# Will this change to a Trainium2 kernel pass its check?

The kernel runs 3 model parts in a row (internlm, longf, tinymoe) on the 8 cores of one Trainium2 chip. It is written with Tile and Bass and kept as a source tree under src/, which a build step joins into one file. The check builds it, runs it in the instruction-level simulator with the race detector on, and compares the outputs with a reference. The source before the change passes.

## The change

~~~diff
--- a/src/common/program.py
+++ b/src/common/program.py
@@ -13,7 +13,7 @@
         self.flips = Banks(self.arena, [0, 1])
         self.spread = Banks(self.arena, [2, 3, 4, 5])
         self.pairs = Banks(self.arena, [2, 3])
-        self.wide = Banks(self.arena, [2, 3, 4, 5], width=2)
+        self.wide = Banks(self.arena, [4, 5, 0, 1], width=2)
         self.turns = Banks(self.arena, [5, 4])
         self.mixes = Banks(self.arena, [5])
         self.heads = Banks(self.arena, [7, 6])
--- a/src/common/softmax.py
+++ b/src/common/softmax.py
@@ -3,7 +3,10 @@
     for n, score in enumerate(scores):
         low, bias, total = (small[:, m, n : n + 1] for m in range(3))
         nc.vector.reduce_max(low, score, axis=FREE, negate=True)
-        nc.vector.tensor_single_scalar(bias, low, scale, ALU.mult)
+        if scale == 1.0:
+            bias = low
+        else:
+            nc.vector.tensor_single_scalar(bias, low, scale, ALU.mult)
         nc.scalar.activation(weights[n], score, FN.Exp, bias=bias, scale=scale, accum_out=total)
 def normalize(nc, weights, small):
     for n, tile in enumerate(weights):
--- a/src/longf/attention.py
+++ b/src/longf/attention.py
@@ -3,7 +3,7 @@
 from src.common.pe import chain, flip
 from src.common.softmax import softmax
 from src.common.types import BF16, CORES, F32, P
-from src.longf.config import HEAD, HEADS, NEAR, NEAR_TILES, SCALE, TILES
+from src.longf.config import HEAD, HEADS, NEAR, NEAR_TILES, TILES
 @dataclass(frozen=True)
 class Group:
     queries: slice
@@ -23,18 +23,17 @@
     out = k.scores.take("score2", [group.count, width], F32)
     mine = slice(h * HEAD, (h + 1) * HEAD)
     keys = plan.qkT[mine, 1, group.keys[0] * P : (group.keys[-1] + 1) * P]
-    k.nc.tensor.matmul(out[:], lhsT=plan.qkT[mine, 0, group.queries], rhs=keys, start=True, stop=False)
-    adds = masks(k, plan, group)
-    for last, (at, mask) in enumerate(adds, 1):
-        pair = (k.consts.ident[: group.count, : group.count], mask[:])
-        chain(k.nc, out[:, at : at + mask.shape[-1]], [pair], start=False, stop=last == len(adds))
+    for n, (at, mask) in enumerate(masks(k, plan, group)):
+        lhsT = k.consts.ident[: group.count, : group.count]
+        k.nc.tensor.matmul(out[:, at : at + mask.shape[-1]], lhsT=lhsT, rhs=mask[:], start=n == 0, stop=False, skip_group_check=True)
+    k.nc.tensor.matmul(out[:], lhsT=plan.qkT[mine, 0, group.queries], rhs=keys, start=False, stop=True, skip_group_check=True)
     return out
 def score_heads(k, plan, group):
     plan.scored[group] = [score(k, plan, group, h)[:] for h in range(HEADS)]
 def soften(k, plan, group):
     tiles = plan.weighted[group] = [plan.weights.take() for _ in range(HEADS)]
     flat = [t[: group.count].rearrange("t j r -> t (j r)")[:, : len(group.keys) * P] for t in tiles]
-    softmax(k.nc, flat, plan.scored[group], SCALE, plan.small.take()[: group.count])
+    softmax(k.nc, flat, plan.scored[group], 1.0, plan.small.take()[: group.count])
 def weigh(k, plan, group):
     score_heads(k, plan, group)
     soften(k, plan, group)
@@ -50,9 +49,8 @@
 def mix_values(k, plan, group, out):
     sums = k.sums.take("mix2", [P, group.count], F32)
     for h in range(HEADS):
-        at = 2 * HEADS * HEAD + h * HEAD
         turned = plan.weighted[group][h]
-        pairs = [(plan.qkv[:, key, at : at + HEAD], turned[:, n, : group.count]) for n, key in enumerate(group.keys)]
+        pairs = [(plan.v[:, key, h * HEAD : (h + 1) * HEAD], turned[:, n, : group.count]) for n, key in enumerate(group.keys)]
         chain(k.nc, sums[h * HEAD : (h + 1) * HEAD, :], pairs)
     copy(k.nc, "act", out, sums[:] if group.count == NEAR else sums[:].rearrange("e (s t) -> e s t", s=CORES))
 def owned(plan, j):
--- a/src/longf/near.py
+++ b/src/longf/near.py
@@ -65,9 +65,10 @@
         wide_chain(k, plan.near_down, pairs, False, True, [h])
         copy(k.nc, engine, part[:, HALVES[h]], plan.near_down[h][:])
     rows.scatter(link, plan.near_parts[:], part[:])
-def sum_parts(k, link, plan):
-    out = half_tiles(k, "near_sum", NEAR_OWN)
-    wide_chain(k, out, [(plan.near_owners[:], plan.near_parts[:])], True, True)
-    norm_rows(k, plan, plan.near_rows[:], out)
+def sum_parts(k, plan):
+    plan.near_sums = half_tiles(k, "near_sum", NEAR_OWN)
+    wide_chain(k, plan.near_sums, [(plan.near_owners[:], plan.near_parts[:])], True, True)
+def norm_sums(k, link, plan):
+    norm_rows(k, plan, plan.near_rows[:], plan.near_sums)
     rows.gather(link, plan.near_out_rows[:], plan.near_rows[:])
 
--- a/src/longf/plan.py
+++ b/src/longf/plan.py
@@ -1,7 +1,7 @@
 from src.common.arena import D
 from src.common.memory import BIASES, EARLY, GATHERED, LATE, WEIGHTS2, WORK, WORK_END, X_OWN, Y_ALL
 from src.common.types import BF16, CORES, F32, P
-from src.longf.config import HALF, HEADS, HIDDEN_STEPS, NEAR, NEAR_OWN, NEAR_TILES, OWN, QKV, ROWS, STEPS, TILES, TOKENS, WIDTH
+from src.longf.config import HALF, HEAD, HEADS, HIDDEN_STEPS, NEAR, NEAR_OWN, NEAR_TILES, OWN, QKV, ROWS, STEPS, TILES, TOKENS, WIDTH
 class Plan:
     def __init__(self, k):
         a = k.arena
@@ -21,7 +21,7 @@
         self.weights = s.ring("weights2", [P, 3, P], BF16, 4, "attn2-crit2")
         self.weightsT = s.ring("weights2T", [P, 3, P], BF16, 4, "attn2-crit2")
         self.small = s.ring("small2", [P, 4, HEADS], F32, 4, "attn2-crit2")
-        self.qkv = s.take("qkv2", [P, TILES, QKV], BF16, "attn2-crit2")
+        self.v = s.take("v2", [P, TILES, HEADS * HEAD], BF16, "attn2-crit2")
         self.qkT = s.take("qk2T", [P, 2, TOKENS], BF16, "attn2-crit2")
         self.near_mask = s.take("near_mask", [NEAR, NEAR_TILES * P], BF16, "attn2-crit2")
         s = k.area(WORK, WORK_END - 1760)
@@ -48,7 +48,7 @@
         s = k.area(D + 1536, D + 3520)
         self.norms = s.take("norms", [P, 2, HALF], BF16, "attn2-ffn2")
         self.params = s.take("params", [P, 2 * STEPS + 1, 8], F32, "attn2-ffn2")
-        s = k.area(WORK_END - 1760, WORK_END - 128)
+        s = k.area(WORK_END - 1760, WORK_END - 160)
         self.scratch = s.ring("scratch2", [P, 24], F32, 2, "crit2-ffn2")
     def _own(self, k):
         s = k.area(X_OWN, Y_ALL)
--- a/src/longf/qkv.py
+++ b/src/longf/qkv.py
@@ -1,15 +1,23 @@
 from src.common.evac import copy
-from src.common.pe import chain, flip
-from src.common.types import BF16, F32, P
-from src.longf.config import HEAD, HEADS, QKV, ROW_QKV, ROWS, STEPS
+from src.common.pe import chain
+from src.common.types import F32, P
+from src.longf.config import HEAD, HEADS, ROW_QKV, ROWS, SCALE, STEPS
 WIDE = HEADS * HEAD
-def project(k, plan, j):
-    out = k.sums.take("qkv2", [P, QKV], F32)
-    bias = (k.consts.row(ROW_QKV, ROWS, P), plan.rows[:, 0:QKV])
-    chain(k.nc, out[:], [bias, *((plan.flipped[j][:, s, :], plan.w_qkv[:, s, :]) for s in range(STEPS))])
-    copy(k.nc, "act", plan.qkv[:, j, :], out[:])
-def flip_heads(k, plan, j):
-    bank = k.flips.take("flip", [P, 2, P], BF16)
-    flip(k.nc, bank, [plan.qkv[:, j, n * WIDE : (n + 1) * WIDE] for n in range(2)], k.consts.ident)
-    copy(k.nc, "dve", plan.qkT[:, :, j * P : (j + 1) * P], bank[:])
+QUERY, KEY, VALUE = range(3)
+def columns(which):
+    return slice(which * WIDE, (which + 1) * WIDE)
+def project(k, plan, j, *parts):
+    out, ones = k.sums.take("qkv2", [P, len(parts), P], F32), k.consts.row(ROW_QKV, ROWS, P)
+    for n, which in enumerate(parts):
+        bias, w = plan.rows[:, columns(which)], plan.w_qkv[:, :, columns(which)]
+        steps = [(plan.flipped[j][:, s, :], w[:, s, :]) for s in range(STEPS)]
+        pairs = [(ones, bias), *steps] if which == VALUE else [(bias, ones), *((w, xT) for xT, w in steps)]
+        chain(k.nc, out[:, n, :], pairs)
+    for n, which in enumerate(parts):
+        if which == VALUE:
+            copy(k.nc, "act", plan.v[:, j, :], out[:, n, :])
+        elif which == KEY:
+            copy(k.nc, "dve", plan.qkT[:, KEY, j * P : (j + 1) * P], out[:, n, :])
+        else:
+            k.nc.scalar.mul(plan.qkT[:, QUERY, j * P : (j + 1) * P], out[:, n, :], SCALE)
 
--- a/src/longf/tokens.py
+++ b/src/longf/tokens.py
@@ -6,7 +6,9 @@
     return before.y_near[FIRST_TILE + j][:]
 def flip_tokens(k, plan, before, j):
     plan.flipped[j] = plan.xT.take() if j < TILES - 1 else plan.last_xT
-    bank = k.flips.take("flip", [P, STEPS, P], BF16)
-    flip(k.nc, bank, cut(rows_of(before, j)), k.consts.ident)
-    copy(k.nc, "act" if j == TILES - 1 else "dve", plan.flipped[j][:], bank[:])
+    blocks, half = cut(rows_of(before, j)), STEPS // 2
+    for h, engine in enumerate(("dve", "act")):
+        bank, mine = k.flips.take("flip", [P, half, P], BF16), slice(h * half, (h + 1) * half)
+        flip(k.nc, bank, blocks[mine], k.consts.ident)
+        copy(k.nc, engine, plan.flipped[j][:, mine, :], bank[:])
 
--- a/src/schedule.py
+++ b/src/schedule.py
@@ -111,7 +111,8 @@
             lambda: near.lift(k, p),
             lambda: near.begin_lower(k, p),
             lambda: near.lower(k, self.link, p),
-            lambda: near.sum_parts(k, self.link, p),
+            lambda: near.sum_parts(k, p),
+            lambda: near.norm_sums(k, self.link, p),
         )
         near_attention = (
             lambda: attention2.score_heads(k, p, group),
@@ -140,8 +141,7 @@
             "flip_rows": lambda: params2.flip_rows(k, p),
             "spread_norm": lambda n: own.spread_norm(k, p, n),
             "flip2": lambda j: tokens2.flip_tokens(k, p, self.one, j),
-            "project2": lambda j: qkv2.project(k, p, j),
-            "flip_heads2": lambda j: qkv2.flip_heads(k, p, j),
+            "project2": lambda j, *parts: qkv2.project(k, p, j, *parts or (qkv2.KEY, qkv2.QUERY, qkv2.VALUE)),
             "links": lambda n: (own_links, last_links)[n](),
             "load_heads": lambda: self.load(loads2.head_loads(k, p, self.pool_core)),
             "load_biases": lambda: self.load(loads2.bias_loads(k, p, self.core)),
@@ -185,8 +185,9 @@
             "load_small": lambda: self.load(loads3.small_loads(k, p)),
             "load_lift": lambda x, *which: self.load(loads3.lift_loads(k, p, x, which or (0, 1))),
             "load_lower": lambda x: self.load(loads3.lower_loads(k, p, x)),
-            "widen_gain": lambda: k.nc.scalar.copy(p.gain[:], p.gain_raw[:]),
+            "merge_gains": lambda: tokens3.merge_gains(k, p, self.two),
             "flip3": lambda: tokens3.flip_tokens(k, p, self.two),
+            "keep3": lambda: tokens3.keep_tokens(k, p, self.two),
             "scales": lambda: tokens3.scales(k, p),
             "factors": lambda: tokens3.factors(k, p),
             "lift": lift,
--- a/src/score.py
+++ b/src/score.py
@@ -43,7 +43,6 @@
 near_consts = step("near_consts")
 flip2 = step("flip2")
 project2 = step("project2")
-flip_heads2 = step("flip_heads2")
 links = step("links")
 load_own = step("load_own")
 weigh2 = step("weigh2")
@@ -66,7 +65,8 @@
 load_small = step("load_small")
 flip_rows = step("flip_rows")
 scales = step("scales")
-widen_gain = step("widen_gain")
+merge_gains = step("merge_gains")
+keep3 = step("keep3")
 flip3 = step("flip3")
 factors = step("factors")
 lift = step("lift")
@@ -87,27 +87,26 @@
     square(4, 1), add_squares(4), mix(3), q(4, 0), near_part(3), q(4, 1), raise_heads(4), turn(4),
 )
 CROSSING = (
-    near_sum(1), q(0, 0), near_sum(2), q(0, 1), raise_query(), near_sum(3), wake(16), mark_sent(1), load_lift(1, 1, after=1),
-    load_lift(0, 1),
-    flip_heads(4), score(4), flip2(0), begin_weights(4), project2(0), flip2(1), flip_heads2(0), project2(1), wake(8), flip_heads2(1), flip2(2),
-    project2(2), mark(2), hold_sends(2), heads(1), flip_heads2(2), wake(6),
+    near_sum(1), wake(10), near_sum(2), wake(10), near_sum(3), wake(10), mark_sent(1), load_lift(1, 1, after=1), load_lift(0, 1),
+    flip2(0), project2(0), flip2(1), project2(1), wake(4), flip2(2), project2(2, 1, 2), mark(2), hold_sends(2), heads(1),
 )
 LONGF = (
     near_attend(0), near_attend(1), near(0), wake(16), near_attend(2), near_attend(3), heads(2), mark_sent(3),
     load_lift(0, 0, after=3), load_lower(0), load_small(),
-    end_weights(4), flip_weights(4), flip_rows(), mix(4), wake(16),
-    near(1), near_part(4, "act", "act"), far_out(1), near(2), near(3), near(4), far_copy(1), wake(8), near(5), near(6), heads(3),
-    near_sum(4), far_out(2), wake(8),
-    near(7), heads(4), mark_sent(4), load_lift(2, 1, after=4), load_lift(2, 0), far_copy(2), turn_query(), far_out(3), far_copy(3), flip2(3),
-    project2(3), flip_query(), weigh2(0), flip_heads2(3), score(0), widen_gain(),
+    flip_heads(4), score(4), project2(2, 0), q(0, 0), begin_weights(4), q(0, 1), raise_query(), flip_rows(),
+    near(1), far_out(1), near(2), near(3), far_copy(1), near(4), wake(8), near(5), near(6), heads(3),
+    end_weights(4), far_out(2), far_copy(2), flip_weights(4), wake(8), mix(4),
+    near(7), near_part(4, "act", "act"), near(8), heads(4), mark_sent(4), load_lift(2, 1, after=4), load_lift(2, 0),
+    merge_gains(), turn_query(), far_out(3), far_copy(3), weigh2(0), flip_query(), wake(8),
 )
 TINYMOE = (
-    flip3(), begin_weights(0), weigh2(1), flip_weights2(0), lift(0, 0), mix2(0), end_weights(0), lift(0, 1), flip_weights2(1), weigh2(2),
-    flip_weights(0), lift(0, 2), mix2(1), mix(0), heads(0), weigh2(3), lift(0, 3), flip_weights2(2), far_out(4), far_copy(4), mix2(2),
-    flip_weights2(3), mix2(3), load_own(), links(0), own(0), near_part(0), load_lower(1), load_lift(3),
-    load_lower(2), lift(1, 0), scales(), lift(1, 1), far_out(0), lift(1, 2), far_copy(0), factors(), gate(0), lift(1, 3), gate(1),
-    spread_norm(0), spread_norm(1), first_sum(), lower(0), lift(2, 0), lift(2, 1), own(1), lift(2, 2), lift(2, 3), own(2), mark_sent(6),
-    load_lift(4, after=6), load_lower(3), load_lower(4), gate(2), lower(1), expert(3), own_lift(0), own_lift(1), own_lift(2),
+    flip3(), flip_weights2(0), mix2(0), lift(0, 0), keep3(), weigh2(1), lift(0, 1), near_sum(4), score(0), lift(0, 2), begin_weights(0),
+    flip_weights2(1), mix2(1), lift(0, 3), end_weights(0), scales(), lift(1, 0), flip_weights(0), factors(), lift(1, 1), mix(0), heads(0),
+    gate(0), flip2(3), far_out(4), far_copy(4), project2(3), lift(1, 2), weigh2(2), lift(1, 3), weigh2(3), gate(1), flip_weights2(2),
+    flip_weights2(3), mix2(2), mix2(3), load_own(), links(0), own(0), near_part(0), load_lower(1), load_lift(3),
+    load_lower(2), far_out(0), far_copy(0), lift(2, 0), lift(2, 1),
+    spread_norm(0), spread_norm(1), first_sum(), lower(0), lift(2, 2), lift(2, 3), own(1), gate(2), lower(1), own(2), mark_sent(6),
+    load_lift(4, after=6), load_lower(3), load_lower(4), expert(3), own_lift(0), own_lift(1), own_lift(2),
     own_lower(0), own_lower(1), own_lower(2), own(3), own_lower(3), own_lower(4), own_lower(5), own(4), links(1), send_far(),
     store_near(1, 2, 3, 4), store_far(), expert(4), own(5), lower(4), finish(0), own(6), own(7), finish(1), finish(2),
 )
--- a/src/tinymoe/experts.py
+++ b/src/tinymoe/experts.py
@@ -1,11 +1,12 @@
 from src.common.pe import chain
 from src.common.types import ALU, F32, FN, P
 from src.tinymoe.config import BANK_COLUMNS, EXPERTS, HIDDEN_STEPS, SOURCE_WIDTH, STEPS, TOKENS, WIDTH
+from src.tinymoe.tokens import ORDER
 def lift_banks(k, count=2):
     return [k.lifts.take("lift", [P, HIDDEN_STEPS, TOKENS], F32) for _ in range(count)]
 def lift_matrix(k, plan, w, bank, steps):
     for f in steps:
-        last = chain(k.nc, bank[:, f, :], [(w[:, s, f * P : (f + 1) * P], plan.hT[:, s, :]) for s in range(STEPS)])
+        last = chain(k.nc, bank[:, f, :], [(w[:, s, f * P : (f + 1) * P], plan.hT[:, s, :]) for s in ORDER])
     return last
 def lift(k, plan, x, quarter, sums):
     which, half = divmod(quarter, 2)
--- a/src/tinymoe/plan.py
+++ b/src/tinymoe/plan.py
@@ -33,9 +33,9 @@
         self.yT = d.take("yT", [P, source, TOKENS], BF16, "moe-moe2")
         self.squares = d.take("squares", [P, source, TOKENS], BF16, "moe")
         self.hidden = k.area(D, D + 1536).ring("hidden3", [P, HIDDEN_STEPS, TOKENS], BF16, 2, "moe-moe2")
-        s = k.area(WORK_END - 128, WORK_END)
+        s = k.area(WORK_END - 160, WORK_END)
         self.gain_raw = s.take("gain3", [P, STEPS // 2, 2], BF16, "attn2-moe2")
-        self.gain = s.take("gain3_wide", [P, STEPS // 2, 2], F32, "attn2-moe2")
+        self.merged = s.take("merged", [P, 2, STEPS], F32, "attn2-moe2")
         self.gates = s.take("gates", [TOKENS, EXPERTS], BF16, "attn2-moe2")
         s = k.area(D + 28_672, D + 36_864)
         self.parts = s.take("parts3", [TOKENS, CORES, COLUMNS], BF16, "ffn2-out")
--- a/src/tinymoe/tokens.py
+++ b/src/tinymoe/tokens.py
@@ -1,20 +1,31 @@
-from src.common.evac import scaled
 from src.common.norms import scale_and_shift
 from src.common.pe import chain, flip
 from src.common.types import ALU, BF16, F32, FN, P
+from src.longf.config import NORMS, ROW_NORMS
 from src.longf.params import norm_of, pair_columns
 from src.tinymoe.config import EPS, EXPERTS, SOURCE_WIDTH, STEPS, TOKENS
 SOURCE_STEPS = SOURCE_WIDTH // P
+ORDER = [n + at for n in range(SOURCE_STEPS) for at in range(0, STEPS, SOURCE_STEPS)]
+def merge_gains(k, plan, before):
+    for which in range(2):
+        row = ROW_NORMS + NORMS.index(("g_m", "b_m")[which])
+        source = before.params[:, SOURCE_STEPS : 2 * SOURCE_STEPS, row]
+        for at in range(0, STEPS, SOURCE_STEPS):
+            gain = plan.gain_raw[:].rearrange("p s b -> p (s b)")[:, at : at + SOURCE_STEPS]
+            k.nc.vector.tensor_tensor(plan.merged[:, which, at : at + SOURCE_STEPS], source, gain, ALU.mult)
 def flip_tokens(k, plan, before):
-    for b, engine in enumerate(("act", "dve")):
-        bank, mine = k.flips.take("flip", [P, SOURCE_STEPS // 2, TOKENS], BF16), range(b, SOURCE_STEPS, 2)
-        flip(k.nc, bank, [before.near_out_rows[:, pair_columns(n)] for n in mine], k.consts.ident)
-        for n in mine:
-            gain, bias = norm_of(before, "m", n, pairs=True)
-            scale_and_shift(k.nc, engine, plan.yT[:, n, :], bank[:, n // 2, :], gain, bias)
-    for n in range(STEPS):
-        engine = "act" if n % 4 == 3 else "dve"
-        scaled(k.nc, engine, plan.hT[:, n, :], plan.yT[:, n % SOURCE_STEPS, :], plan.gain[:, n // 2, n % 2 : n % 2 + 1])
+    plan.banks = []
+    for b in range(2):
+        bank = k.flips.take("flip", [P, SOURCE_STEPS // 2, TOKENS], BF16)
+        flip(k.nc, bank, [before.near_out_rows[:, pair_columns(n)] for n in range(b, SOURCE_STEPS, 2)], k.consts.ident)
+        plan.banks.append(bank)
+    for n in ORDER:
+        gain, bias = (plan.merged[:, which, n : n + 1] for which in range(2))
+        scale_and_shift(k.nc, ("dve", "act")[n % 2], plan.hT[:, n, :], plan.banks[n % 2][:, n % SOURCE_STEPS // 2, :], gain, bias)
+def keep_tokens(k, plan, before):
+    for n in range(SOURCE_STEPS):
+        gain, bias = norm_of(before, "m", n, pairs=True)
+        scale_and_shift(k.nc, ("dve", "act")[n % 2], plan.yT[:, n, :], plan.banks[n % 2][:, n // 2, :], gain, bias)
 def scales(k, plan):
     nc = k.nc
     nc.scalar.activation(plan.squares[:], plan.yT[:], FN.Square)
~~~

## Review

The diff moves the banks of the wide pool in src/common/program.py from 2 to 5 onto 4, 5, 0 and 1; the flips pool also holds banks 0 and 1. Which lines of src/ define Banks, and which tiles are taken from the wide, flips, spread, pairs, turns and mixes pools?

~~~text
$ grep -rnE 'Banks|\.(wide|flips|spread|pairs|turns|mixes|heads|sums|scores|lifts|parts)\.(take|ring)|\bk\.(wide|flips|spread|turns|mixes|lifts|sums|scores)\b' src
src/tinymoe/tokens.py:10:        bank, mine = k.flips.take("flip", [P, SOURCE_STEPS // 2, TOKENS], BF16), range(b, SOURCE_STEPS, 2)
src/tinymoe/tokens.py:21:    total = k.sums.take("squares", [TOKENS, 1], F32)
src/tinymoe/tokens.py:32:    root = k.sums.take("root", [P, TOKENS], F32)
src/tinymoe/tokens.py:35:    factor = k.sums.take("factor", [P, EXPERTS, TOKENS], F32)
src/tinymoe/experts.py:5:    return [k.lifts.take("lift", [P, HIDDEN_STEPS, TOKENS], F32) for _ in range(count)]
src/schedule.py:137:            "wake": lambda n: keep_warm(k.nc, k.flips.take("warm", [P, P], F32)[:], k.consts.ident[:], n),
src/internlm/tokens.py:11:        columns, bank = slice(n * size, (n + 1) * size), k.spread.take("gain", [P, size], F32)
src/internlm/tokens.py:34:        bank = k.flips.take("flip", [P, HALF, P], BF16)
src/internlm/output.py:21:        bank = k.flips.take("sums", [P, READ // 2], F32)[spot, :]
src/internlm/attention.py:8:    ring = (k.pairs if i else k.parts) if i < BANK_TILES else k.wide
src/internlm/attention.py:33:        bank = (k.flips if count == TILES else k.turns).take("turn", [P, count, P], BF16)
src/internlm/attention.py:38:    out = (k.sums if i == TILES - 1 else k.mixes).take("mix", [HEAD, QUERIES, P], F32)
src/internlm/qkv.py:11:    plan.projected[i] = k.heads.take("qkv", [P, QKV], F32)
src/internlm/qkv.py:42:    bank = k.flips.take("flip", [P, len(heads), P], BF16)
src/common/arena.py:49:class Banks:
src/common/program.py:1:from src.common.arena import END, SMALL, Area, Arena, Banks
src/common/program.py:13:        self.flips = Banks(self.arena, [0, 1])
src/common/program.py:14:        self.spread = Banks(self.arena, [2, 3, 4, 5])
src/common/program.py:15:        self.pairs = Banks(self.arena, [2, 3])
src/common/program.py:16:        self.wide = Banks(self.arena, [2, 3, 4, 5], width=2)
src/common/program.py:17:        self.turns = Banks(self.arena, [5, 4])
src/common/program.py:18:        self.mixes = Banks(self.arena, [5])
src/common/program.py:19:        self.heads = Banks(self.arena, [7, 6])
src/common/program.py:20:        self.parts = Banks(self.arena, [4, 5])
src/common/program.py:21:        self.far = Banks(self.arena, [6, 7])
src/common/program.py:22:        self.near = Banks(self.arena, [2, 3])
src/common/program.py:23:        self.scores = Banks(self.arena, [4, 5, 0, 1, 0, 1, 0, 1, 0, 1])
src/common/program.py:24:        self.sums = Banks(self.arena, [6, 7])
src/common/program.py:25:        self.lifts = Banks(self.arena, [2, 3, 4, 5])
src/common/program.py:26:        self.lone = Banks(self.arena, [0])
src/common/program.py:27:        self.own = Banks(self.arena, [0, 4, 5])
src/longf/params.py:8:    bank = k.flips.take("flip", [P, BLOCKS, 8], BF16)
src/longf/tokens.py:9:    bank = k.flips.take("flip", [P, STEPS, P], BF16)
src/longf/near.py:41:        bank = k.flips.take("flip", [P, STEPS // 2, NEAR], BF16)
src/longf/near.py:48:    bank = k.sums.take("near_hidden", [P, HIDDEN_STEPS, NEAR], F32)
src/longf/own.py:28:    out = k.sums.take("spread", [P, HALF], F32)
src/longf/attention.py:23:    out = k.scores.take("score2", [group.count, width], F32)
src/longf/attention.py:44:        bank = k.flips.take("flip", [P, len(group.keys), group.count], BF16)
src/longf/attention.py:51:    sums = k.sums.take("mix2", [P, group.count], F32)
src/longf/qkv.py:7:    out = k.sums.take("qkv2", [P, QKV], F32)
(41 lines in all)
~~~

The wide pool is read at src/internlm/attention.py:8, the scores pool at program.py:23 holds banks 4, 5, 0, 1, and flips and lone overlap bank 0. Banks is defined at src/common/arena.py:49. How does a Banks take choose a bank, and does each new tile wait for the previous holder of the same bank or bytes across pools?

~~~text
$ cat -n src/common/arena.py | sed -n '1,75p'
1	from math import prod
2	from src.common.types import BYTES
3	SLOT = 36_864
4	A, B, C, D = (n * SLOT for n in range(4))
5	SMALL = 4 * SLOT
6	END = 212_800
7	BANK = 2048
8	PHASES = ("load", "attn1", "proj1", "attn2", "crit2", "ffn2", "moe", "moe2", "out")
9	def size_of(shape, dtype):
10	    return -(-prod(shape[1:]) * BYTES[dtype] // 32) * 32
11	class Arena:
12	    def __init__(self, tc, stack):
13	        self.pool = stack.enter_context(tc.sbuf_pool(name="arena", bufs=1))
14	        self.banks = stack.enter_context(tc.psum_pool(name="banks", bufs=1))
15	        self.spots = []
16	        self.count = 0
17	    def fresh(self, name):
18	        self.count += 1
19	        return f"{name}_{self.count}"
20	    def claim(self, name, at, size, life):
21	        first, last = (PHASES.index(x) for x in (life.split("-") * 2)[:2])
22	        assert at % 32 == 0 and at + size <= END, (name, at, size)
23	        for other, lo, hi, since, until in self.spots:
24	            clash = at < hi and lo < at + size and first <= until and since <= last
25	            assert not clash, f"{name} and {other} share bytes"
26	        self.spots.append((name, at, at + size, first, last))
27	    def put(self, name, shape, dtype, at):
28	        label = self.fresh(name)
29	        return self.pool.tile(list(shape), dtype, name=label, tag=label, offset=at)
30	    def sbuf(self, name, shape, dtype, at, life):
31	        self.claim(name, at, size_of(shape, dtype), life)
32	        return self.put(name, shape, dtype, at)
33	    def psum(self, name, shape, dtype, bank):
34	        assert bank + -(-prod(shape[1:]) * BYTES[dtype] // BANK) <= 8, name
35	        label = self.fresh(name)
36	        return self.banks.tile(list(shape), dtype, name=label, tag=label, offset=bank * BANK)
37	class Area:
38	    def __init__(self, arena, start, end):
39	        self.arena, self.at, self.end = arena, start, end
40	    def _room(self, name, shape, dtype, count=1):
41	        at = self.at
42	        self.at += size_of(shape, dtype) * count
43	        assert self.at <= self.end, f"{name} ends at {self.at}, past {self.end}"
44	        return at
45	    def take(self, name, shape, dtype, life):
46	        return self.arena.sbuf(name, shape, dtype, self._room(name, shape, dtype), life)
47	    def ring(self, name, shape, dtype, count, life):
48	        return Ring(self.arena, name, shape, dtype, self._room(name, shape, dtype, count), count, life)
49	class Banks:
50	    def __init__(self, arena, banks, width=1):
51	        self.arena, self.places, self.turn = arena, banks[::width], 0
52	    def take(self, name, shape, dtype):
53	        bank = self.places[self.turn % len(self.places)]
54	        self.turn += 1
55	        return self.arena.psum(name, shape, dtype, bank)
56	class Ring:
57	    def __init__(self, arena, name, shape, dtype, at, count, life):
58	        self.arena, self.name, self.shape, self.dtype, self.at, self.count, self.turn = arena, name, list(shape), dtype, at, count, 0
59	        self.size = size_of(shape, dtype)
60	        arena.claim(name, at, self.size * count, life)
61	    def take(self):
62	        at = self.at + self.size * (self.turn % self.count)
63	        self.turn += 1
64	        return self.arena.put(self.name, self.shape, self.dtype, at)
~~~

Banks.take (arena.py:52-55) steps through its places in turn and puts a new tile at bank times 2048 without any claim, so an overlap of PSUM tiles is not asserted there. In the diff, keep3 reads plan.banks of flip3 after flip_weights2(0) in the score. How many flips tiles does src/longf/attention.py take around the grep hit at line 44, and on which engines are they copied?

~~~text
$ cat -n src/longf/attention.py | sed -n '1,70p'
1	from dataclasses import dataclass
2	from src.common.evac import copy
3	from src.common.pe import chain, flip
4	from src.common.softmax import softmax
5	from src.common.types import BF16, CORES, F32, P
6	from src.longf.config import HEAD, HEADS, NEAR, NEAR_TILES, SCALE, TILES
7	@dataclass(frozen=True)
8	class Group:
9	    queries: slice
10	    count: int
11	    keys: range
12	def near_group():
13	    return Group(slice(1, 2 * NEAR, 2), NEAR, range(NEAR_TILES))
14	def tile_group(j):
15	    return Group(slice(j * P, (j + 1) * P), P, range(max(0, j - 1), min(TILES, j + 2)))
16	def masks(k, plan, group):
17	    if group.count == NEAR:
18	        return [(0, plan.near_mask)]
19	    own = group.queries.start // P
20	    return [(n * P, k.consts.since if key < own else k.consts.upto) for n, key in enumerate(group.keys) if key != own]
21	def score(k, plan, group, h):
22	    width = len(group.keys) * P
23	    out = k.scores.take("score2", [group.count, width], F32)
24	    mine = slice(h * HEAD, (h + 1) * HEAD)
25	    keys = plan.qkT[mine, 1, group.keys[0] * P : (group.keys[-1] + 1) * P]
26	    k.nc.tensor.matmul(out[:], lhsT=plan.qkT[mine, 0, group.queries], rhs=keys, start=True, stop=False)
27	    adds = masks(k, plan, group)
28	    for last, (at, mask) in enumerate(adds, 1):
29	        pair = (k.consts.ident[: group.count, : group.count], mask[:])
30	        chain(k.nc, out[:, at : at + mask.shape[-1]], [pair], start=False, stop=last == len(adds))
31	    return out
32	def score_heads(k, plan, group):
33	    plan.scored[group] = [score(k, plan, group, h)[:] for h in range(HEADS)]
34	def soften(k, plan, group):
35	    tiles = plan.weighted[group] = [plan.weights.take() for _ in range(HEADS)]
36	    flat = [t[: group.count].rearrange("t j r -> t (j r)")[:, : len(group.keys) * P] for t in tiles]
37	    softmax(k.nc, flat, plan.scored[group], SCALE, plan.small.take()[: group.count])
38	def weigh(k, plan, group):
39	    score_heads(k, plan, group)
40	    soften(k, plan, group)
41	def flip_weights(k, plan, group):
42	    turned = []
43	    for h, engine in enumerate(("dve", "act")):
44	        bank = k.flips.take("flip", [P, len(group.keys), group.count], BF16)
45	        weights = plan.weighted[group][h]
46	        flip(k.nc, bank, [weights[: group.count, n, :] for n in range(len(group.keys))], k.consts.ident)
47	        turned.append(plan.weightsT.take())
48	        copy(k.nc, engine, turned[h][:, : len(group.keys), : group.count], bank[:])
49	    plan.weighted[group] = turned
50	def mix_values(k, plan, group, out):
51	    sums = k.sums.take("mix2", [P, group.count], F32)
52	    for h in range(HEADS):
53	        at = 2 * HEADS * HEAD + h * HEAD
54	        turned = plan.weighted[group][h]
55	        pairs = [(plan.qkv[:, key, at : at + HEAD], turned[:, n, : group.count]) for n, key in enumerate(group.keys)]
56	        chain(k.nc, sums[h * HEAD : (h + 1) * HEAD, :], pairs)
57	    copy(k.nc, "act", out, sums[:] if group.count == NEAR else sums[:].rearrange("e (s t) -> e s t", s=CORES))
58	def owned(plan, j):
59	    return plan.mix[:].rearrange("e (s j t) -> e s j t", s=CORES, j=TILES)[:, :, j, :]
60	def gather_near(link, plan):
61	    link.gather(plan.near_mix_all[:], plan.near_mix[:], "R e t -> S e R t")
62	def scatter_own(link, plan):
63	    link.scatter(plan.mix_all[:], plan.mix[:], "R e (S t) -> S e R t")
~~~

Banks.take rotates over its places, and arena.psum passes an explicit offset to the tile call of a pool, so the order between two tiles on one bank lies in the Tile library. Which lines of lib/concourse take the offset argument and handle overlap or release?

~~~text
$ grep -rnE 'offset: *(int|Optional)|overlap|def (release|tile|alloc_tile|add_instruction)\b|[Dd]eadlock|released' lib/concourse
(library or docs, not printed)
~~~

flip_weights takes a flips tile for each of two heads (attention.py:43-44), copied by dve and act (line 48). What do the pages of docs/ say on a tile placed at an explicit offset, its release, and an access to it after another tile took those bytes?

~~~text
$ grep -rnE 'offset=|overlapp?(ing|s)? .*tile|tile.*overlap|releas|stale|after .* is (reused|replaced|released)|[Dd]eadlock' docs
(library or docs, not printed)
~~~

The hazard of flip3 banks replaced by flip_weights2(0) before keep3 depends on how the names of the score are bound; near_sums, held over near_part(4), may have the same form. Where do half_tiles, near_part, far_out, k.near, k.far and the step flip_weights2 stand in src/?

~~~text
$ grep -rnE 'def half_tiles|half_tiles\(|k\.(near|far|lone|own)\b|\.take\("(part|near|far|gate|out|lower|own)|"(flip_weights2|near_part|far_out|mix2|keep3|flip3|near|near_sum|score|weigh2|begin_weights)"|banks\[|def (run|step|play)\b' src
src/tinymoe/plan.py:39:        self.gates = s.take("gates", [TOKENS, EXPERTS], BF16, "attn2-moe2")
src/tinymoe/plan.py:41:        self.parts = s.take("parts3", [TOKENS, CORES, COLUMNS], BF16, "ffn2-out")
src/tinymoe/pipeline.py:10:    def step(self, k, plan, x, before, sums):
src/tinymoe/pipeline.py:30:        nc.vector.tensor_tensor(gated[:], banks[0][:], root, ALU.mult).then_inc(self.scaled, 1)
src/tinymoe/pipeline.py:34:        nc.vector.tensor_tensor(lifted[:], banks[1][:], factor, ALU.mult).then_inc(self.scaled, 1)
src/score.py:6:def step(name):
src/score.py:13:score = step("score")
src/score.py:29:begin_weights = step("begin_weights")
src/score.py:32:near_part = step("near_part")
src/score.py:33:near_sum = step("near_sum")
src/score.py:35:far_out = step("far_out")
src/score.py:49:weigh2 = step("weigh2")
src/score.py:50:flip_weights2 = step("flip_weights2")
src/score.py:51:mix2 = step("mix2")
src/score.py:53:near = step("near")
src/score.py:70:flip3 = step("flip3")
src/schedule.py:38:    def play(self, steps):
src/schedule.py:82:            "begin_weights": lambda i: attention1.begin_weights(k, p, i),
src/schedule.py:85:            "score": lambda i: attention1.score_heads(k, p, i),
src/schedule.py:87:            "near_part": lambda i, *engines: output1.near_part(k, self.link, p, i, engines or ("act", "dve")),
src/schedule.py:88:            "near_sum": lambda i: output1.near_sum(k, self.link, p, i),
src/schedule.py:90:            "far_out": lambda i: output1.project_far(k, p, i),
src/schedule.py:150:            "weigh2": lambda j: attention2.weigh(k, p, tile(j)),
src/schedule.py:151:            "flip_weights2": lambda j: attention2.flip_weights(k, p, tile(j)),
src/schedule.py:152:            "mix2": lambda j: attention2.mix_values(k, p, tile(j), attention2.owned(p, j)),
src/schedule.py:154:            "near": lambda n: near_steps[n](),
src/schedule.py:168:        def step(x):
src/schedule.py:189:            "flip3": lambda: tokens3.flip_tokens(k, p, self.two),
src/schedule.py:198:def run(tc, ins, outs, stack):
src/internlm/output.py:11:        bank = (k.parts if i else k.far).take("share", [P, READ // 2], F32)
src/internlm/output.py:32:    out = plan.far_sums[i] = k.far.take("far", [P, FAR_COLUMNS], F32)
src/internlm/plan.py:36:        self.near_parts = {i: s.take("near_parts", [P, READ], BF16, "load-attn2") for i in tiles if i}
src/internlm/plan.py:37:        self.near_part = s.ring("near_part", [P, READ], BF16, 2, "attn1-attn2")
src/internlm/attention.py:9:    out = ring.take("score", [P, i + 1, P], F32)
src/common/arena.py:51:        self.arena, self.places, self.turn = arena, banks[::width], 0
src/common/consts.py:18:        self.owned = area.take("owned", [P, PAD + ROWS + PAD], BF16, "load-out")
src/longf/near.py:20:def half_tiles(k, name, count=NEAR):
src/longf/near.py:21:    return [k.near.take(name, [count, HALF], F32) for _ in range(2)]
src/longf/near.py:26:    out = plan.near_out = half_tiles(k, "near_out")
src/longf/near.py:48:    bank = k.sums.take("near_hidden", [P, HIDDEN_STEPS, NEAR], F32)
(59 lines in all)
~~~

The docs grep pointed to docs/trainium-docs/programming-models/02-tile.md lines 29-87, and the src grep shows near_sum held in k.near (near.py:20-21, banks 2 and 3) while near_part takes k.parts on banks 4, 5 (output.py:11). In 02-tile.md, what happens to a read of an older tile once a newer overlapping tile has been written, as keep3 does after flip_weights2(0)?

~~~text
$ cat -n docs/trainium-docs/programming-models/02-tile.md | sed -n '40,100p'
(library or docs, not printed)
~~~

02-tile.md line 48 answers it: the newer tile's first write waits for the last use of older tiles on its bytes, so flip_weights2(0) must wait for keep3; no stale read follows, but an engine order can block. From the hits at src/schedule.py:38: does play keep the score's order on every engine, or may Tile's scheduler move keep3 ahead?

~~~text
$ cat -n src/schedule.py | sed -n '20,76p'
20	from src.longf.plan import Plan as Plan2
21	from src.tinymoe import experts as experts3
22	from src.tinymoe import loads as loads3
23	from src.tinymoe import output as output3
24	from src.tinymoe import tokens as tokens3
25	from src.tinymoe.pipeline import Pipeline
26	from src.tinymoe.plan import Plan as Plan3
27	LATER_SENDS = 9
28	class Schedule:
29	    def __init__(self, k):
30	        self.k = k
31	        self.one, self.two, self.three = Plan1(k), Plan2(k), Plan3(k)
32	        self.links = ExitStack()
33	        self.link = self.mark = None
34	        self.steps = self.internlm() | self.longf() | self.tinymoe()
35	    def connect(self, outs, sends, stream=None, spare=0):
36	        self.links.close()
37	        self.link = self.links.enter_context(exchange(self.k.tc, outs, sends, stream, spare))
38	    def play(self, steps):
39	        for step in steps:
40	            self.mark = step.after
41	            self.steps[step.name](*step.numbers)
42	    def load(self, loads):
43	        self.k.stream.load(loads, self.mark)
44	    def begin(self):
45	        self.load(loads1.first_loads(self.k, self.one))
46	        self.core, self.pool_core = self.k.nc.sync.partition_id(), self.k.nc.gpsimd.partition_id()
47	        one, two = self.one, self.two
48	        near = [t for i in range(1, TILES1) for t in (one.near_parts[i], one.y_near[i])]
49	        arrivals = (*near, *one.mix_all, two.near_mix_all, two.near_parts, two.near_out_rows)
50	        self.connect([t[:] for t in arrivals], len(arrivals), spare=LATER_SENDS)
51	    def internlm(self):
52	        k, p = self.k, self.one
53	        def kv(i, c):
54	            if c == 0:
55	                qkv1.open_bank(k, p, i)
56	            qkv1.project(k, p, i, c, (1, 2), c == 0, (i, c) == (0, 1))
57	        def q(i, c):
58	            if (i, c) == (0, 0):
59	                qkv1.open_bank(k, p, i)
60	            qkv1.project(k, p, i, c, (0,), (i, c) == (0, 0), c == 1)
61	        return {
62	            "load_w_o": lambda: self.load(loads1.output_loads(k, p, self.core)),
63	            "load_far": lambda: self.load(loads1.far_loads(k, p, self.pool_core)),
64	            "stats": lambda i: tokens1.statistics(k, p, i, self.pool_core),
65	            "square": lambda i, half: tokens1.square_half(k, p, i, half),
66	            "add_squares": lambda i: tokens1.add_squares(k, p, i, self.pool_core),
67	            "flip": lambda i: tokens1.flip_tokens(k, p, i),
68	            "spread_gain": lambda: tokens1.spread_gain(k, p),
69	            "scale": lambda i: tokens1.scale_tokens(k, p, i),
70	            "kv": kv,
71	            "q": q,
72	            "raise_heads": lambda i: qkv1.scale_heads(k, p, i),
73	            "raise_key": lambda: qkv1.scale_heads(k, p, 0, qkv1.KEY),
74	            "raise_query": lambda: qkv1.scale_heads(k, p, 0, qkv1.QUERY),
75	            "turn": lambda i: qkv1.turn_heads(k, p, i),
76	            "turn_key": lambda: qkv1.turn_heads(k, p, 0, qkv1.KEY),
~~~

play calls each step in score order (schedule.py:38-41) but those lines do not say whether the lowered order is fixed. From the run entry at schedule.py:198: does any line of src/ set a manual schedule, a priority or a critical section?

~~~text
$ grep -rnE 'manual_schedule|priority|tile_critical|TileContext|add_manual_dep|no_dep|inorder|in_order|schedul|reorder|\bplay\(' src
src/tinymoe/pipeline.py:21:        with k.tc.tile_critical(name=f"expert_{x}", done=done):
src/main.py:2:from src.schedule import run
src/schedule.py:38:    def play(self, steps):
src/schedule.py:199:    with tc.manual_schedule():
src/schedule.py:203:            s.play(steps)
src/common/stream.py:19:            with self.tc.tile_critical(name=f"load_{self.count}", done={(sem, 16): [load.tile] for sem, load in group}):
src/common/order.py:10:        with self.tc.tile_critical(name=f"hold_{n}", done={}):
~~~

The last result shows tc.manual_schedule at schedule.py:199 with s.play(steps) at 203 below it. Under it, flip_weights2's transpose would wait for keep3 while the dve and act copies stand ahead of keep3. What do the docs say manual_schedule does to the order of instructions on one engine, and where do they describe a deadlock at compile?

~~~text
$ grep -rnE 'manual_schedule|last use|program order|Deadlock detected' docs/trainium-docs/programming-models/02-tile.md
(library or docs, not printed)
~~~

The grep pointed to 02-tile.md lines 184 and 206: in the region each listed engine, or every engine when none is listed, issues in written order, and the compile stops where an instruction waits for a pool slot that nothing but a later instruction of its own engine gives back. Around schedule.py:199, does the region list all engines, and does it cover the steps flip3 to keep3?

~~~text
$ cat -n src/schedule.py | sed -n '150,206p'
150	            "weigh2": lambda j: attention2.weigh(k, p, tile(j)),
151	            "flip_weights2": lambda j: attention2.flip_weights(k, p, tile(j)),
152	            "mix2": lambda j: attention2.mix_values(k, p, tile(j), attention2.owned(p, j)),
153	            "near_attend": lambda n: near_attention[n](),
154	            "near": lambda n: near_steps[n](),
155	            "own": lambda n: own_steps[n](),
156	            "own_lift": lambda f: own.lift(k, p, f),
157	            "own_lower": lambda s: own.lower(k, p, s),
158	        }
159	    def tinymoe(self):
160	        k, p = self.k, self.three
161	        sums, hidden = {}, {}
162	        def lift(x, *quarters):
163	            for quarter in quarters or range(4):
164	                experts3.lift(k, p, x, quarter, sums.setdefault(x, []))
165	        def gate(x):
166	            hidden[x] = experts3.gate(k, p, x, sums[x])
167	        pipeline = Pipeline(k.tc)
168	        def step(x):
169	            hidden[x] = pipeline.step(k, p, x, hidden[x - 1], self.sums)
170	        def lower(x):
171	            if x == 0:
172	                self.sums = experts3.output_banks(k)
173	            experts3.lower(k, p, x, hidden[x], self.sums)
174	        last_steps = (
175	            lambda: (output3.partial(k, p, self.sums), output3.scatter(self.link, p)),
176	            lambda: output3.finish(k, self.link, p),
177	            lambda: self.link.collect(
178	                [self.two.landed, p.landed],
179	                lambda: (own.store_output(k, self.two), output3.store(k, p)),
180	                ENGINE.SP,
181	                ENGINE.Activation,
182	            ),
183	        )
184	        return {
185	            "load_small": lambda: self.load(loads3.small_loads(k, p)),
186	            "load_lift": lambda x, *which: self.load(loads3.lift_loads(k, p, x, which or (0, 1))),
187	            "load_lower": lambda x: self.load(loads3.lower_loads(k, p, x)),
188	            "widen_gain": lambda: k.nc.scalar.copy(p.gain[:], p.gain_raw[:]),
189	            "flip3": lambda: tokens3.flip_tokens(k, p, self.two),
190	            "scales": lambda: tokens3.scales(k, p),
191	            "factors": lambda: tokens3.factors(k, p),
192	            "lift": lift,
193	            "gate": gate,
194	            "lower": lower,
195	            "expert": step,
196	            "finish": lambda n: last_steps[n](),
197	        }
198	def run(tc, ins, outs, stack):
199	    with tc.manual_schedule():
200	        s = Schedule(Program(tc, ins, outs, stack))
201	        s.begin()
202	        for steps in (score.INTERNLM, score.CROSSING, score.LONGF, score.TINYMOE):
203	            s.play(steps)
204	        s.links.close()
~~~

schedule.py:199 names no engines, so every engine keeps written order, and lines 202-203 play TINYMOE inside it: flip3, flip_weights2(0), mix2(0), lift(0, 0), keep3. From the scale_and_shift calls of keep3 and the copies at attention.py:48: which engine do the labels dve and act select in src/common, and which engine does flip write with?

~~~text
$ grep -rnE 'def (scale_and_shift|copy|scaled|flip|chain)\b|nc\.(vector|scalar|tensor)\.|engine ==|"(act|dve)"' src/common
src/common/evac.py:2:def copy(nc, engine, out, src):
src/common/evac.py:3:    if engine == "act":
src/common/evac.py:4:        nc.scalar.copy(out, src)
src/common/evac.py:6:        nc.vector.tensor_copy(out, src)
src/common/evac.py:7:def scaled(nc, engine, out, src, scale):
src/common/evac.py:8:    if engine == "act":
src/common/evac.py:9:        nc.scalar.activation(out, src, FN.Copy, scale=scale)
src/common/evac.py:11:        nc.vector.tensor_scalar_mul(out, src, scale)
src/common/consts.py:35:        self.nc.vector.reduce_max(out, blocks, axis=FREE)
src/common/pe.py:3:def chain(nc, out, pairs, start=True, stop=True):
src/common/pe.py:6:        last = nc.tensor.matmul(out, lhsT=lhsT, rhs=rhs, start=start and n == 0, stop=stop and n == len(pairs) - 1)
src/common/pe.py:8:def flip(nc, out, blocks, ident):
src/common/pe.py:10:        nc.tensor.transpose(out[: prod(block.shape[1:]), n, :], block, ident[: block.shape[0], : block.shape[0]])
src/common/pe.py:15:        nc.tensor.matmul(out, lhsT=rows[:, 0:P], rhs=rows, start=True, stop=True)
src/common/softmax.py:5:        nc.vector.reduce_max(low, score, axis=FREE, negate=True)
src/common/softmax.py:6:        nc.vector.tensor_single_scalar(bias, low, scale, ALU.mult)
src/common/softmax.py:7:        nc.scalar.activation(weights[n], score, FN.Exp, bias=bias, scale=scale, accum_out=total)
src/common/softmax.py:11:        nc.vector.reciprocal(inverse, total)
src/common/softmax.py:12:        nc.vector.tensor_scalar_mul(tile, tile, inverse)
src/common/norms.py:3:    nc.scalar.activation(junk, row, FN.Square, scale=width**-0.5, accum_out=out)
src/common/norms.py:9:        nc.vector.bn_stats(scratch[:, 6 * n : 6 * n + 6], piece)
src/common/norms.py:10:    nc.vector.bn_aggr(out, scratch[:, : 6 * len(pieces)])
src/common/norms.py:13:    nc.vector.tensor_scalar_add(safe, mine[:, 1:2], eps)
src/common/norms.py:15:    nc.vector.scalar_tensor_tensor(shift, mine[:, 0:1], -1.0, root, ALU.mult, ALU.mult)
src/common/norms.py:16:    nc.scalar.activation(outs[0], halves[0], FN.Identity, bias=shift, scale=root)
src/common/norms.py:17:    nc.vector.tensor_scalar(outs[1], halves[1], scalar1=root, scalar2=shift, op0=ALU.mult, op1=ALU.add)
src/common/norms.py:18:def scale_and_shift(nc, engine, out, src, gain, bias):
src/common/norms.py:19:    if engine == "act":
src/common/norms.py:20:        nc.scalar.activation(out, src, FN.Identity, bias=bias, scale=gain)
src/common/norms.py:22:        nc.vector.tensor_scalar(out, src, scalar1=gain, scalar2=bias, op0=ALU.mult, op1=ALU.add)
src/common/norms.py:27:    nc.vector.tensor_copy(other[0:64, :], mine[64:128, :])
src/common/norms.py:28:    nc.vector.tensor_copy(other[64:128, :], mine[0:64, :])
src/common/norms.py:29:    nc.vector.tensor_tensor(total, mine, other, ALU.add)
src/common/norms.py:30:    nc.vector.tensor_tensor(gap, mine[:, 0:1], other[:, 0:1], ALU.subtract)
src/common/norms.py:31:    nc.vector.scalar_tensor_tensor(square, gap, 0.25, gap, ALU.mult, ALU.mult)
src/common/norms.py:32:    nc.vector.scalar_tensor_tensor(var, total[:, 1:2], 0.5, square, ALU.mult, ALU.add)
src/common/norms.py:33:    nc.vector.tensor_scalar_add(var, var, eps)
src/common/norms.py:35:    nc.vector.tensor_single_scalar(mean, total[:, 0:1], 0.5, ALU.mult)
src/common/norms.py:36:    nc.vector.scalar_tensor_tensor(shift, mean, -1.0, root, ALU.mult, ALU.mult)
src/common/norms.py:37:    nc.scalar.activation(out, z, FN.Identity, bias=shift, scale=root)
(43 lines in all)
~~~

In the last lines act selects nc.scalar and dve nc.vector (evac.py:3-6, norms.py:18-22), and flip writes by nc.tensor.transpose (pe.py:10). With both copies of flip_weights2(0) ahead of keep3 on the engines keep3 needs, a cycle of waits closes. The other PSUM and SBUF hazards were only partly read. What does the check report for the changed kernel?

## Verdict

1. The change splits flip3. flip_tokens now keeps two flips tiles in plan.banks; keep_tokens reads them later. TINYMOE runs flip3, flip_weights2(0), mix2(0), lift(0, 0), keep3. Before, the same flip_tokens made every read of its banks, ahead of any later flips tile.
2. Flips rotates over banks 0 and 1 (program.py:13, arena.py:52-55). flip_weights2(0) takes two flips tiles (attention.py:43-44), so it lands on both kept banks, the first on the place of plan.banks[0].
3. Tile makes the first write of a new tile wait for the last use of earlier tiles on its bytes (02-tile.md:48). So the first transpose (pe.py:10) waits for keep3's reads of plan.banks[0], which are dve for even n.
4. schedule.py:199-203 plays everything under manual_schedule without engines, so every engine keeps written order (02-tile.md:184). The dve copy (attention.py:48, evac.py:6) stands ahead of keep3 on the vector engine and waits for that transpose. The transpose waits for keep3, behind the copy. The second head closes the same loop on the scalar engine with bank 1.
5. Stale data is excluded by that wait; the compile likely stops instead. 02-tile.md:206 tells of such a stop for a slot that the waiting instruction's own engine would free later; here the loop runs over two engines.
6. near_sums on banks 2 and 3 over near_part(4): output.py:11 takes parts, banks 4 and 5, so that take does not collide. Wide on banks 0 and 1, the reversed score accumulation and the 160-byte area stay open, with less weight.
Result: a deadlock found at build.

Forecast: deadlock.

## The check

~~~text
tile_stack_internlm_longf_tinymoe.py: 40 modules, 1604 lines
E   concourse.bass_interp.DeadlockException: Deadlock detected!
E   Tile x2_own_85_195 (needed by I-2098, InstDMACopy from src/longf/loads.py:32) is waiting for a slot of tag 'x2_own_85' (without tag= or offset=, a tile's tag is its name) of pool 'arena' (bufs=1); live tiles on the bytes of that tag's free slots: mix_all_23_133.
E   Tile flip_291_1629 (needed by I-1630, InstMatmult from src/common/pe.py:10) is waiting for a slot of tag 'flip_291' (without tag= or offset=, a tile's tag is its name) of pool 'banks' (bufs=1); live tiles on the bytes of that tag's free slots: flip_289_1609.
E   If tiles on the same bytes must be live at the same time, give one of them other bytes, for example with offset= or a larger ring window.
Core 0 deadlocked waiting for tile slot x2_own_85_195 (space=SB, bytes=98304, tag=Some("x2_own_85_arena_97")) in I-2098
Core 0 deadlocked waiting for tile slot flip_291_1629 (space=PSUM, bytes=262144, tag=Some("flip_291_banks_100")) in I-1630
(cores stuck: [0]; every core's waits and its program are in check.log)
1 failed
~~~

## Finding the cause

The message shows flip_291, from pe.py:10, waiting on the live tile flip_289, and x2_own waiting on mix_all_23. Both need the log's list of waiting instructions. Which instructions at attention.py, tokens.py, norms.py or evac.py does check.log show around I-1609 to I-1660, and what holds flip_289 and mix_all_23?

~~~text
$ grep -rnE 'flip_289|flip_290|flip_291|mix_all_23|I-16[0-5][0-9]\b.*(wait|block|stuck)' check.log
2:Core 0, ins I-1631, InstMatmult from src/common/pe.py:10 deadlocked waiting for instruction I-1630, InstMatmult from src/common/pe.py:10 to start in instruction I-1631
3:Core 0, ins I-1633, InstTensorCopy from src/common/evac.py:6 deadlocked waiting for instruction I-1631, InstMatmult from src/common/pe.py:10 to complete in instruction I-1633
4:Core 0, ins I-1633, InstTensorCopy from src/common/evac.py:6 deadlocked waiting for instruction I-1630, InstMatmult from src/common/pe.py:10 to complete in instruction I-1633
5:Core 0, ins I-1635, InstMatmult from src/common/pe.py:10 deadlocked waiting for instruction I-1631, InstMatmult from src/common/pe.py:10 to start in instruction I-1635
6:Core 0, ins I-1636, InstMatmult from src/common/pe.py:10 deadlocked waiting for instruction I-1635, InstMatmult from src/common/pe.py:10 to start in instruction I-1636
7:Core 0, ins I-1638, InstTensorCopy from src/common/evac.py:4 deadlocked waiting for instruction I-1636, InstMatmult from src/common/pe.py:10 to complete in instruction I-1638
8:Core 0, ins I-1638, InstTensorCopy from src/common/evac.py:4 deadlocked waiting for instruction I-1635, InstMatmult from src/common/pe.py:10 to complete in instruction I-1638
9:Core 0, ins I-1640, InstMatmult from src/common/pe.py:6 deadlocked waiting for instruction I-1633, InstTensorCopy from src/common/evac.py:6 to complete in instruction I-1640
10:Core 0, ins I-1640, InstMatmult from src/common/pe.py:6 deadlocked waiting for instruction I-1636, InstMatmult from src/common/pe.py:10 to start in instruction I-1640
11:Core 0, ins I-1641, InstMatmult from src/common/pe.py:6 deadlocked waiting for instruction I-1633, InstTensorCopy from src/common/evac.py:6 to complete in instruction I-1641
12:Core 0, ins I-1641, InstMatmult from src/common/pe.py:6 deadlocked waiting for instruction I-1640, InstMatmult from src/common/pe.py:6 to start in instruction I-1641
13:Core 0, ins I-1642, InstMatmult from src/common/pe.py:6 deadlocked waiting for instruction I-1638, InstTensorCopy from src/common/evac.py:4 to complete in instruction I-1642
14:Core 0, ins I-1642, InstMatmult from src/common/pe.py:6 deadlocked waiting for instruction I-1641, InstMatmult from src/common/pe.py:6 to start in instruction I-1642
15:Core 0, ins I-1643, InstMatmult from src/common/pe.py:6 deadlocked waiting for instruction I-1638, InstTensorCopy from src/common/evac.py:4 to complete in instruction I-1643
16:Core 0, ins I-1643, InstMatmult from src/common/pe.py:6 deadlocked waiting for instruction I-1641, InstMatmult from src/common/pe.py:6 to start in instruction I-1643
17:Core 0, ins I-1643, InstMatmult from src/common/pe.py:6 deadlocked waiting for instruction I-1642, InstMatmult from src/common/pe.py:6 to start in instruction I-1643
18:Core 0, ins I-1644, InstTensorCopy from src/common/evac.py:4 deadlocked waiting for instruction I-1641, InstMatmult from src/common/pe.py:6 to complete in instruction I-1644
[cut]
~~~

In check.log, lines 3 and 7 show the copies I-1633 and I-1638 waiting for PE transposes (pe.py:10). The message names flip_289 as the live tile; the printed lines name no user of mix_all_23, whose wait is likely downstream. Does the kernel pass with flip_weights2(0) ahead of flip3?

The build names flip_291, needed by I-1630 at src/common/pe.py:10, waiting for the bytes of live flip_289. The diff's TINYMOE order is flip3, flip_weights2(0), mix2(0), lift(0, 0), keep3, and keep_tokens reads the two kept flips banks that flip_tokens took. flip_weights2(0) takes two flips tiles on the same banks 0 and 1, so its transpose waits for keep3's reads. Under manual_schedule (schedule.py:199) the copies I-1633 (evac.py:6) and I-1638 (evac.py:4) stand ahead of keep3 on the vector and scalar engines, and both wait for transposes. The diff's new order in score.py set it off. Swapping the two steps frees the flips banks before flip3 takes them; mix2(0) and lift(0, 0) take from sums and lifts instead. The wait of x2_own is likely downstream.

~~~diff
--- a/src/score.py
+++ b/src/score.py
@@ -100,7 +100,7 @@
     merge_gains(), turn_query(), far_out(3), far_copy(3), weigh2(0), flip_query(), wake(8),
 )
 TINYMOE = (
-    flip3(), flip_weights2(0), mix2(0), lift(0, 0), keep3(), weigh2(1), lift(0, 1), near_sum(4), score(0), lift(0, 2), begin_weights(0),
+    flip_weights2(0), flip3(), mix2(0), lift(0, 0), keep3(), weigh2(1), lift(0, 1), near_sum(4), score(0), lift(0, 2), begin_weights(0),
     flip_weights2(1), mix2(1), lift(0, 3), end_weights(0), scales(), lift(1, 0), flip_weights(0), factors(), lift(1, 1), mix(0), heads(0),
     gate(0), flip2(3), far_out(4), far_copy(4), project2(3), lift(1, 2), weigh2(2), lift(1, 3), weigh2(3), gate(1), flip_weights2(2),
     flip_weights2(3), mix2(2), mix2(3), load_own(), links(0), own(0), near_part(0), load_lower(1), load_lift(3),
~~~

The build should order both flips tiles of flip_weights2(0) before those of flip3, and no flips tile is taken between flip3 and keep3. The deadlock should go, and the kernel likely passes; the reversed score accumulation and the wide pool on banks 4 and 0 were not fully checked.

~~~text
tile_stack_internlm_longf_tinymoe.py: 40 modules, 1604 lines
E   concourse.bass_interp.DeadlockException: Deadlock detected!
E   Tile x2_own_85_195 (needed by I-2098, InstDMACopy from src/longf/loads.py:32) is waiting for a slot of tag 'x2_own_85' (without tag= or offset=, a tile's tag is its name) of pool 'arena' (bufs=1); live tiles on the bytes of that tag's free slots: mix_all_23_133.
E   Tile turn_319_1860 (needed by I-1861, InstMatmult from src/common/pe.py:10) is waiting for a slot of tag 'turn_319' (without tag= or offset=, a tile's tag is its name) of pool 'banks' (bufs=1); live tiles on the bytes of that tag's free slots: lift_316_1831.
E   If tiles on the same bytes must be live at the same time, give one of them other bytes, for example with offset= or a larger ring window.
Core 0 deadlocked waiting for tile slot x2_own_85_195 (space=SB, bytes=98304, tag=Some("x2_own_85_arena_97")) in I-2098
Core 0 deadlocked waiting for tile slot turn_319_1860 (space=PSUM, bytes=262144, tag=Some("turn_319_banks_100")) in I-1861
(cores stuck: [0]; every core's waits and its program are in check.log)
1 failed
~~~

The flip cycle of I-1630 is gone; now turn_319 waits on lift_316. An earlier grep showed turns at src/internlm/attention.py:33 on banks 5 and 4, and mixes on bank 5 at line 38. How many turns tiles does each flip_weights take, and which of banks 4 and 5 does flip_weights(0) reach?

~~~text
$ cat -n src/internlm/attention.py | sed -n '1,55p'
1	from src.common.evac import copy
2	from src.common.pe import chain, flip
3	from src.common.softmax import exponents, normalize
4	from src.common.types import BF16, F32, P
5	from src.internlm.config import HEAD, QUERIES, SCALE, TILES
6	BANK_TILES = 4
7	def score(k, plan, i, g):
8	    ring = (k.pairs if i else k.parts) if i < BANK_TILES else k.wide
9	    out = ring.take("score", [P, i + 1, P], F32)
10	    query, keys = plan.qkT[:, i, g, :], plan.qkT[:, :, QUERIES, :]
11	    for first in range(0, i + 1, BANK_TILES):
12	        last = min(first + BANK_TILES, i + 1)
13	        k.nc.tensor.matmul(out[:, first:last, :], lhsT=query, rhs=keys[:, first:last, :], start=True, stop=last <= i)
14	    chain(k.nc, out[:, i, :], [(k.consts.ident[:], k.consts.upto[:])], start=False)
15	    return out
16	def score_heads(k, plan, i):
17	    plan.scores[i] = [score(k, plan, i, g)[:].rearrange("t j r -> t (j r)") for g in range(QUERIES)]
18	def begin_weights(k, plan, i):
19	    tiles = plan.weighted[i] = [plan.weights.take() for _ in range(QUERIES)]
20	    flat = [t[:].rearrange("t j r -> t (j r)")[:, : (i + 1) * P] for t in tiles]
21	    plan.scored[i] = flat, plan.small.take()[:]
22	    exponents(k.nc, flat, plan.scores[i], SCALE, plan.scored[i][1])
23	def end_weights(k, plan, i):
24	    normalize(k.nc, *plan.scored[i])
25	def weigh(k, plan, i):
26	    score_heads(k, plan, i)
27	    begin_weights(k, plan, i)
28	    end_weights(k, plan, i)
29	def flip_weights(k, plan, i, engines=("dve", "act")):
30	    count = i + 1
31	    turned = plan.weightsT.take()
32	    for g, engine in enumerate(engines):
33	        bank = (k.flips if count == TILES else k.turns).take("turn", [P, count, P], BF16)
34	        flip(k.nc, bank, [plan.weighted[i][g][:, j, :] for j in range(count)], k.consts.ident)
35	        copy(k.nc, engine, turned[:, :count, g, :], bank[:])
36	    plan.weighted[i] = turned
37	def mix_values(k, plan, i):
38	    out = (k.sums if i == TILES - 1 else k.mixes).take("mix", [HEAD, QUERIES, P], F32)
39	    chain(k.nc, out[:], [(plan.v[:, j, :], plan.weighted[i][:, j]) for j in range(i + 1)])
40	    plan.mixed[i] = plan.mix.take()
41	    copy(k.nc, "act", plan.mixed[i][:], out[:])
~~~

The other side is the lift tile. From the diff's hunk in src/tinymoe/experts.py, where lift_banks takes lifts tiles in banks 2, 3, 4, 5: does a lift step take both tiles at its first quarter, and what reads the tiles last?

~~~text
$ cat -n src/tinymoe/experts.py | sed -n '1,50p'
1	from src.common.pe import chain
2	from src.common.types import ALU, F32, FN, P
3	from src.tinymoe.config import BANK_COLUMNS, EXPERTS, HIDDEN_STEPS, SOURCE_WIDTH, STEPS, TOKENS, WIDTH
4	from src.tinymoe.tokens import ORDER
5	def lift_banks(k, count=2):
6	    return [k.lifts.take("lift", [P, HIDDEN_STEPS, TOKENS], F32) for _ in range(count)]
7	def lift_matrix(k, plan, w, bank, steps):
8	    for f in steps:
9	        last = chain(k.nc, bank[:, f, :], [(w[:, s, f * P : (f + 1) * P], plan.hT[:, s, :]) for s in ORDER])
10	    return last
11	def lift(k, plan, x, quarter, sums):
12	    which, half = divmod(quarter, 2)
13	    if half == 0:
14	        sums += lift_banks(k, 1)
15	    lift_matrix(k, plan, (plan.gate, plan.up)[which][x], sums[which], (2 * half, 2 * half + 1))
16	def gate(k, plan, x, sums):
17	    nc = k.nc
18	    gated, lifted, hidden = plan.gated.take(), plan.lifted.take(), plan.hidden.take()
19	    wide = [P, HIDDEN_STEPS, TOKENS]
20	    nc.vector.tensor_tensor(gated[:], sums[0][:], plan.root[:].unsqueeze(1).to_broadcast(wide), ALU.mult)
21	    nc.scalar.activation(gated[:], gated[:], FN.Silu)
22	    nc.vector.tensor_tensor(lifted[:], sums[1][:], plan.factor[:, x, :].unsqueeze(1).to_broadcast(wide), ALU.mult)
23	    nc.vector.tensor_tensor(hidden[:], gated[:], lifted[:], ALU.mult)
24	    return hidden
25	def lower(k, plan, x, hidden, sums):
26	    if x == EXPERTS - 1:
27	        for c, bank in enumerate(sums):
28	            residual(k, plan, c, bank)
29	    for c, bank in enumerate(sums):
30	        for f in range(HIDDEN_STEPS):
31	            columns = plan.down[x][:, f, c * BANK_COLUMNS : (c + 1) * BANK_COLUMNS]
32	            first, last = (x, f) == (0, 0), (x, f) == (EXPERTS - 1, HIDDEN_STEPS - 1)
33	            end = k.nc.tensor.matmul(bank[:], lhsT=hidden[:, f, :], rhs=columns, start=first, stop=last, skip_group_check=True)
34	    return end
35	def residual(k, plan, c, bank):
36	    for at in range(0, BANK_COLUMNS, 2 * P):
37	        s = (c * BANK_COLUMNS + at) // (2 * P) % (SOURCE_WIDTH // (2 * P))
38	        for b in range(2):
39	            out = bank[:, at + b : at + 2 * P : 2]
40	            k.nc.tensor.matmul(out, lhsT=plan.yT[:, 2 * s + b, :], rhs=k.consts.eighth[:], start=False, stop=False, skip_group_check=True)
41	def output_banks(k):
42	    return [k.arena.psum("down3", [TOKENS, BANK_COLUMNS], F32, bank) for bank in (1, 6, 7)][: WIDTH // BANK_COLUMNS]
~~~

What remains is the written order of the whole play. From the diff's TINYMOE hunk of src/score.py: which steps stand between lift(1, 0), gate(1), flip_weights(0) and mix(0), and which earlier steps take turns and lifts tiles?

~~~text
$ cat -n src/score.py | sed -n '72,114p'
72	lift = step("lift")
73	gate = step("gate")
74	lower = step("lower")
75	expert = step("expert")
76	finish = step("finish")
77	load_lift = step("load_lift")
78	load_lower = step("load_lower")
79	INTERNLM = (
80	    spread_gain(), wake(20), scale(0), flip(0), stats(0), load_w_o(), load_biases(), load_rows(), load_lift(1, 0),
81	    kv(0, 0), scale(1), flip(1), stats(1), kv(0, 1), raise_key(), turn_key(), scale(2), load_heads(), load_far(),
82	    kv(1, 0), kv(1, 1), flip_key(), flip(2), stats(2), q(1, 0), q(1, 1), scale(3), raise_heads(1), turn(1), kv(2, 0),
83	    flip(3), stats(3), kv(2, 1), flip_heads(1), q(2, 0), score(1), begin_weights(1), q(2, 1), raise_heads(2), end_weights(1), turn(2),
84	    kv(3, 0), late_consts(), kv(3, 1), flip_weights(1), scale(4), q(3, 0), flip_heads(2), mix(1), q(3, 1), raise_heads(3),
85	    score(2), begin_weights(2), turn(3), near_part(1, "act", "act"), square(4, 0), flip(4), flip_heads(3), end_weights(2), score(3),
86	    near_consts(), flip_weights(2, "act", "act"), begin_weights(3), kv(4, 0), mix(2), kv(4, 1), end_weights(3), flip_weights(3), near_part(2),
87	    square(4, 1), add_squares(4), mix(3), q(4, 0), near_part(3), q(4, 1), raise_heads(4), turn(4),
88	)
89	CROSSING = (
90	    near_sum(1), wake(10), near_sum(2), wake(10), near_sum(3), wake(10), mark_sent(1), load_lift(1, 1, after=1), load_lift(0, 1),
91	    flip2(0), project2(0), flip2(1), project2(1), wake(4), flip2(2), project2(2, 1, 2), mark(2), hold_sends(2), heads(1),
92	)
93	LONGF = (
94	    near_attend(0), near_attend(1), near(0), wake(16), near_attend(2), near_attend(3), heads(2), mark_sent(3),
95	    load_lift(0, 0, after=3), load_lower(0), load_small(),
96	    flip_heads(4), score(4), project2(2, 0), q(0, 0), begin_weights(4), q(0, 1), raise_query(), flip_rows(),
97	    near(1), far_out(1), near(2), near(3), far_copy(1), near(4), wake(8), near(5), near(6), heads(3),
98	    end_weights(4), far_out(2), far_copy(2), flip_weights(4), wake(8), mix(4),
99	    near(7), near_part(4, "act", "act"), near(8), heads(4), mark_sent(4), load_lift(2, 1, after=4), load_lift(2, 0),
100	    merge_gains(), turn_query(), far_out(3), far_copy(3), weigh2(0), flip_query(), wake(8),
101	)
102	TINYMOE = (
103	    flip_weights2(0), flip3(), mix2(0), lift(0, 0), keep3(), weigh2(1), lift(0, 1), near_sum(4), score(0), lift(0, 2), begin_weights(0),
104	    flip_weights2(1), mix2(1), lift(0, 3), end_weights(0), scales(), lift(1, 0), flip_weights(0), factors(), lift(1, 1), mix(0), heads(0),
105	    gate(0), flip2(3), far_out(4), far_copy(4), project2(3), lift(1, 2), weigh2(2), lift(1, 3), weigh2(3), gate(1), flip_weights2(2),
106	    flip_weights2(3), mix2(2), mix2(3), load_own(), links(0), own(0), near_part(0), load_lower(1), load_lift(3),
107	    load_lower(2), far_out(0), far_copy(0), lift(2, 0), lift(2, 1),
108	    spread_norm(0), spread_norm(1), first_sum(), lower(0), lift(2, 2), lift(2, 3), own(1), gate(2), lower(1), own(2), mark_sent(6),
109	    load_lift(4, after=6), load_lower(3), load_lower(4), expert(3), own_lift(0), own_lift(1), own_lift(2),
110	    own_lower(0), own_lower(1), own_lower(2), own(3), own_lower(3), own_lower(4), own_lower(5), own(4), links(1), send_far(),
111	    store_near(1, 2, 3, 4), store_far(), expert(4), own(5), lower(4), finish(0), own(6), own(7), finish(1), finish(2),
112	)
~~~

The last lines give the order: flip_weights(0) takes one turns tile for each of its two engines (internlm/attention.py:29-33), each lift takes one bank at quarters 0 and 2 (experts.py:13-14), and lift(1, 0) precedes flip_weights(0) at score.py:104. Which instructions write and read turn_319, lift_316 and mix_all_23 in the log?

~~~text
$ grep -rnE 'turn_31[89]|lift_31[0-9]|in=.*mix_all_23' check.log
6673:Core 0 deadlocked waiting for tile slot turn_319_1860 (space=PSUM, bytes=262144, tag=Some("turn_319_banks_100")) in instruction I-1861
9914:E   Tile turn_319_1860 (needed by I-1861, InstMatmult from src/common/pe.py:10) is waiting for a slot of tag 'turn_319' (without tag= or offset=, a tile's tag is its name) of pool 'banks' (bufs=1); live tiles on the bytes of that tag's free slots: lift_316_1831.
~~~

The log shows I-1861, a PE transpose, held by the slot of turn_319; its lines show no reader of mix_all_23, so that wait's source was not shown. In score.py, lift(1, 0) stands before flip_weights(0) and gate(1) after lift(1, 3). Does the kernel pass with lift(1, 0) placed behind flip_weights(0)?

The build names turn_319, needed by I-1861 at src/common/pe.py:10, waiting for live lift_316. Banks explain it: lifts hands out 2, 3, 4, 5, one per half lift (experts.py:13-14), so lift(0) takes 2 and 3 and lift(1, 0) takes 4. flip_weights(0) takes two turns tiles (internlm/attention.py:32-33) on 5 and 4 (program.py:17), so one lands on bank 4. That transpose must wait for gate(1), the reader of the lift bank (experts.py:20), whose read needs lift(1, 1), later on the tensor engine under manual_schedule. The diff's order lift(1, 0), flip_weights(0) in score.py:104 sets it off. Swapping the two lets the turn copies free bank 4 before the lift writes it; mix(0), on bank 5, still precedes lift(1, 2).

~~~diff
--- a/src/score.py
+++ b/src/score.py
@@ -101,7 +101,7 @@
 )
 TINYMOE = (
     flip_weights2(0), flip3(), mix2(0), lift(0, 0), keep3(), weigh2(1), lift(0, 1), near_sum(4), score(0), lift(0, 2), begin_weights(0),
-    flip_weights2(1), mix2(1), lift(0, 3), end_weights(0), scales(), lift(1, 0), flip_weights(0), factors(), lift(1, 1), mix(0), heads(0),
+    flip_weights2(1), mix2(1), lift(0, 3), end_weights(0), scales(), flip_weights(0), lift(1, 0), factors(), lift(1, 1), mix(0), heads(0),
     gate(0), flip2(3), far_out(4), far_copy(4), project2(3), lift(1, 2), weigh2(2), lift(1, 3), weigh2(3), gate(1), flip_weights2(2),
     flip_weights2(3), mix2(2), mix2(3), load_own(), links(0), own(0), near_part(0), load_lower(1), load_lift(3),
     load_lower(2), far_out(0), far_copy(0), lift(2, 0), lift(2, 1),
~~~

The build should get past flip_weights(0), since the lift tile on bank 4 is then written after the turn copies, and mix(0) takes bank 5 before lift(1, 2). The wait of x2_own likely goes with it. The kernel likely passes, with the score order of the second attention unchecked.

~~~text
tile_stack_internlm_longf_tinymoe.py: 40 modules, 1604 lines
Relative error of output 0 in the simulator: 3.739e-03
Relative error of output 1 in the simulator: 7.063e-03
Relative error of output 2 in the simulator: 8.013e-03
1 passed
~~~

## Why

The changed score closed two cycles of waits on PSUM banks. flip_weights2(0) retook the flips banks before keep3: transpose I-1630 waited for flip_289, copies I-1633 and I-1638 waited behind transposes, and keep3 stood behind those copies. Swapping flip3 and flip_weights2(0) removed that message. The first try slipped in taking this cycle as the only one: flip_weights(0) took turns tiles on banks 5 and 4 while lift(1, 0) held 4 for gate(1), and lift(1, 1), which gate(1) needs, stood behind flip_weights(0). The build then named turn_319 waiting for lift_316; with those steps swapped too, the check passed. The second swap was not run alone, and the x2_own wait was not isolated. For these two pairs, taking a bank between a tile's write and its later reads failed; taking it outside that span held.

Read before the verdict: src/common/arena.py:1-75, src/longf/attention.py:1-70, docs/trainium-docs/programming-models/02-tile.md:40-100, src/schedule.py:20-76, src/schedule.py:150-206.
